# Will this change to a Trainium2 kernel pass its check?

The kernel runs 3 model parts in a row (w2v, aftf, olmo1) on the 8 cores of one Trainium2 chip. It is written with Tile and Bass and kept as a source tree under src/, which a build step joins into one file. The check builds it, runs it in the instruction-level simulator with the race detector on, and compares the outputs with a reference. The source before the change passes.

## The change

~~~diff
--- a/src/aftf/mlp.py
+++ b/src/aftf/mlp.py
@@ -10,10 +10,11 @@
     def up(self, i):
         nc, ps = self.env.nc, self.ups()
         for k in range(KT):
-            nc.tensor.matmul(ps[:], self.weights.up.view[:, k, i * P : (i + 1) * P], self.h[:, :, k, :], start=k == 0, stop=k == KT - 1)
+            last = nc.tensor.matmul(ps[:], self.weights.up.view[:, k, i * P : (i + 1) * P], self.h[:, :, k, :], start=k == 0, stop=k == KT - 1)
         nc.scalar.activation(self.hid[:, i, :], ps[:], ACT.Gelu_apprx_tanh, bias=self.b_up[:, i : i + 1])
         if i == HID_TILES - 1:
             self.weights.up.done()
+        return last
     def down(self, m):
         nc, ps = self.env.nc, self.downs()
         for i in range(HID_TILES):
--- a/src/common/stream.py
+++ b/src/common/stream.py
@@ -1,5 +1,7 @@
+from concourse import mybir
 from src.common.arena import SLOTS
 from src.common.base import BF16, P
+WAIT = mybir.DependencyInfo(mybir.DependencyClass.Sync, mybir.DependencyReason.DATA)
 SLOT = 4096
 class Block:
     def __init__(self, stream, srcs):
@@ -11,14 +13,17 @@
         return one
     def done(self):
         self.stream.release(self)
-def fetch(env, sem, tile, transfers, queue=None):
+def fetch(env, sem, tile, transfers, queue=None, behind=None):
     with env.tc.tile_critical(name="fetch", done={(sem, 16 * len(transfers)): [tile]}):
+        if behind is not None:
+            env.tc.add_manual_dep(env.tc.active_crit_inst, behind.ins.name, WAIT, reason="gate of the stream")
         for dst, src in transfers:
             (queue or env.nc.sync).dma_start(dst, src).then_inc(sem, 16)
 class Stream:
     def __init__(self, env, slots):
         self.env, self.slots, self.blocks, self.loaded, self.freed = env, slots, [], 0, 0
         self.sems = [env.tc.alloc_semaphore(f"slot{i}") for i in range(SLOTS)]
+        self.gate, self.paused = None, False
     def plan(self, loads):
         new = [Block(self, src if isinstance(src, list) else [src]) for src in loads]
         self.blocks += new
@@ -31,12 +36,22 @@
                 _, k, n = src.shape
                 block.views.append(slot[:, at : at + k * n].rearrange("p (k n) -> p k n", k=k))
                 at += k * n
-            fetch(self.env, self.sems[self.loaded % SLOTS], slot, list(zip(block.views, block.srcs)))
+            fetch(self.env, self.sems[self.loaded % SLOTS], slot, list(zip(block.views, block.srcs)), behind=self.gate)
             self.loaded += 1
     def release(self, block):
         block.over = True
         while self.freed < len(self.blocks) and self.blocks[self.freed].over:
             self.freed += 1
+        if not self.paused:
+            self.fill(self.freed + SLOTS)
+    def pause(self):
+        self.paused = True
+    def more(self, count, gate):
+        self.gate = gate
+        assert self.loaded + count <= self.freed + SLOTS
+        self.fill(self.loaded + count)
+    def resume(self, gate):
+        self.paused, self.gate = False, gate
         self.fill(self.freed + SLOTS)
 def row_tiles(w):
     return w[:, :].rearrange("(k p) n -> p k n", p=P)
--- a/src/olmo1/glu.py
+++ b/src/olmo1/glu.py
@@ -10,7 +10,7 @@
         for side in range(2):
             ps, w = banks[side](), blocks[i // 2 * 2 + side].view
             for k in range(KT2):
-                nc.tensor.matmul(ps[:], w[:, k, c], h[:, k, :], start=k == 0, stop=k == KT2 - 1)
+                last = nc.tensor.matmul(ps[:], w[:, k, c], h[:, k, :], start=k == 0, stop=k == KT2 - 1)
             sides.append(ps)
         silu = silus()
         nc.scalar.activation(silu[:], sides[0][:], ACT.Silu)
@@ -18,7 +18,7 @@
         if i % 2:
             blocks[i - 1].done()
             blocks[i].done()
-        between.get(i, lambda: None)()
+        between.get(i, lambda last: None)(last)
     return out
 def down_product(env, blocks, hid, part, t):
     nc = env.nc
--- a/src/schedule.py
+++ b/src/schedule.py
@@ -58,11 +58,11 @@
         env.cols.load(env, env.hold, 7, "rest", aftf_config.VECTORS + olmo1_config.VECTORS, env.nc.gpsimd)
         held["near"] = Near(env, side)
         held["rows"] = own.load_rows(env, side)
-    attend(env, more_loads, lambda: held["near"].exponentials(), w2v, lands.mix)
+    attend(env, more_loads, w2v, lands.mix)
     env.cols.turn(env, "w2v")
     env.cols.turn(env, "rest")
     near = held["near"]
-    near.turn()
+    near.exponentials()
     tail = arena.space("work")
     z = tail.tile([P, KT, OWN], F32, "w2v_z")
     h2 = tail.tile([P, KT, OWN], BF16, "w2v_h2")
@@ -83,6 +83,7 @@
     mlp(range(0, FULL), every, wide_hids, (0, 1, 2), True).run()
     own.add_bias(env, z)
     mlp(range(FULL, 8), NEXT, hids[NEXT.stop], (0, 1, 2), False).run()
+    env.stream.pause()
     rest = mlp(range(FULL, 8), REST, hids[REST.stop], (0, 1), True)
     output.add_up(env, acc, z, y, NEXT)
     x, a = y[:, :, NEXT], tail.over()
@@ -93,7 +94,9 @@
     norm.mean()
     norm.variance(load, then=tables.GELU)
     aftf_own.gather_norm(env, norm, h, lands.h1)
-    rest.step(10)
+    rest.step(4)
+    near.turn()
+    rest.step(6)
     f = Features(env, a.over(), aftf, lands.h1, near.turned)
     f.keys()
     f.values()
@@ -114,7 +117,8 @@
     flat = "p k t -> p (k t)"
     env.links.gather([(lands.h2[:].rearrange("p r k t -> p r (k t)"), o.h[:].rearrange(flat))], "R p f -> S p R f")
     m = SharedMlp(env, o.space.over(), aftf, lands.h2, env.cols["aftf_b_mup"])
-    for i in range(aftf_config.HID_TILES):
+    env.stream.more(5, m.up(0))
+    for i in range(1, aftf_config.HID_TILES):
         m.up(i)
     for i in range(KT):
         m.down(i)
@@ -133,7 +137,7 @@
     def load_residual():
         held["res"] = finish.residual(env, space, lands.y1)
         env.nc.sync.dma_start(env.outs[1][:, :], lands.y1)
-    hid = glu.hidden(env, space, olmo1.glu, h, {0: send_y1, 1: send_y0, 4: load_residual})
+    hid = glu.hidden(env, space, olmo1.glu, h, {0: lambda _: send_y1(), 1: lambda _: send_y0(), 2: env.stream.resume, 4: lambda _: load_residual()})
     env.links.store(held["sent"], [(env.outs[0][:, :], lands.y0)])
     return space, hid, held["res"]
 def last_part(env, weights, lands, state):
--- a/src/w2v/attend.py
+++ b/src/w2v/attend.py
@@ -1,12 +1,13 @@
 from src.common import tables
 from src.common.base import BF16, CORES, P
+from src.common.warm import warm
 from src.w2v.config import OWN
 from src.w2v.entry import Entry
 from src.w2v.maxima import Maxima
 from src.w2v.mixing import Mixing
 from src.w2v.qkv import Heads, Projection
 PROJECT = [
-    *(("T", 2), ("Q", 0, 0), ("K", 0, 0), ("V", 0, 0), ("T", 3), ("T", 4), ("T", 5), ("Q", 0, 1), ("K", 0, 1), ("V", 0, 1)),
+    *(("Q", 0, 0), ("K", 0, 0), ("V", 0, 0), ("T", 2), ("T", 3), ("T", 4), ("T", 5), ("Q", 0, 1), ("K", 0, 1), ("V", 0, 1)),
     *(("T", 6), ("M", 2), ("T", 7), ("M", 2), ("Q", 1, 0), ("M", 2), ("K", 1, 0), ("M", 2), ("V", 1, 0), ("M", 1), ("T", 8), ("M", 1)),
     *(("R", 0, 0), ("T", 9), ("M", 2), ("M", 2), ("Q", 1, 1), ("M", 2), ("K", 1, 1), ("M", 2), ("M", 2), ("V", 1, 1)),
 ]
@@ -20,10 +21,11 @@
     *(("E", 1, 0, 3), ("E", 1, 0, 4), ("E", 1, 1, 0), ("S", 1, 0), ("E", 1, 1, 1), ("F", 1, 0), ("S", 1, 1), ("E", 1, 1, 2), ("F", 1, 1)),
     *(("E", 1, 1, 3), ("E", 1, 1, 4), ("S", 1, 2), ("S", 1, 3), ("F", 1, 2), ("S", 1, 4), ("F", 1, 3), ("F", 1, 4)),
 ]
-def attend(env, more_loads, between, weights, own):
+def attend(env, more_loads, weights, own):
     tables.switch(env, tables.LOGEXP)
     work, ring = env.arena.space("work"), env.arena.space("ring", skip=env.arena.base_of_slot(8))
     entry = Entry(env, ring)
+    warm(env, 7, 4.5)
     entry.load(0, 2)
     env.stream.fill(1)
     entry.load(2, 5)
@@ -63,7 +65,6 @@
     for name in MIX_FIRST:
         step(name)
     mixing.more_banks()
-    between()
     for name in MIX_SECOND:
         step(name)
     env.links.scatter([(own[:], mix[:])], "R p S a -> S p R a")
~~~

## Review

Nothing has been read yet beyond the diff, which touches the weight stream, near.turn and warm; most of the changed orders lie in src/schedule.py. In which order do the first 80 lines of src/schedule.py plan loads, open spaces and run near and attend?

~~~text
$ cat -n src/schedule.py | sed -n '1,80p'
1	from contextlib import ExitStack
2	from src.aftf import config as aftf_config
3	from src.aftf import loads as aftf_loads
4	from src.aftf import own as aftf_own
5	from src.aftf.features import Features
6	from src.aftf.mlp import SharedMlp
7	from src.aftf.near import Near
8	from src.common import tables
9	from src.common.arena import SLOTS, Arena
10	from src.common.base import BF16, ENG, F32, KT, P
11	from src.common.columns import Columns
12	from src.common.consts import Consts
13	from src.common.env import Env
14	from src.common.exchange import session
15	from src.common.lands import FirstLands, LastLands, SecondLands
16	from src.common.mlp import Pass
17	from src.common.project import Accumulators
18	from src.common.rows import to_rows
19	from src.common.stream import SLOT, Stream
20	from src.common.warm import warm
21	from src.olmo1 import config as olmo1_config
22	from src.olmo1 import entry, finish, glu
23	from src.olmo1 import loads as olmo1_loads
24	from src.w2v import config as w2v_config
25	from src.w2v import loads as w2v_loads
26	from src.w2v import output, own
27	from src.w2v.attend import attend
28	from src.w2v.config import FULL, NEXT, OWN, REST
29	def run(tc, ins, outs):
30	    with ExitStack() as st:
31	        env = Env(tc, tc.nc, ins, outs)
32	        env.arena = Arena(st, tc)
33	        env.hold = env.arena.space("hold")
34	        st.enter_context(tc.manual_schedule(engines={ENG.PE, ENG.SP, ENG.Activation, ENG.DVE}))
35	        env.consts, env.cols = Consts(env), Columns()
36	        env.stream = Stream(env, env.arena.space("ring").turns(SLOTS, [P, SLOT], BF16, "slot"))
37	        plan = env.stream.plan
38	        weights = (
39	            w2v_loads.Weights(plan(w2v_loads.loads(ins))),
40	            aftf_loads.Weights(plan(aftf_loads.loads(ins))),
41	            olmo1_loads.Weights(plan(olmo1_loads.loads(ins))),
42	        )
43	        lands = FirstLands(env)
44	        with session(env, lands, 3):
45	            state = first_part(env, weights, lands)
46	        lands = SecondLands(env)
47	        with session(env, lands, 5):
48	            state = second_part(env, weights, lands, state)
49	        lands = LastLands(env)
50	        with session(env, lands, 4):
51	            last_part(env, weights[2], lands, state)
52	def first_part(env, weights, lands):
53	    arena, (w2v, aftf, _) = env.arena, weights
54	    side = arena.space("lands", skip=12 * 1024)
55	    held = {}
56	    def more_loads():
57	        env.cols.load(env, env.hold, 6, "w2v", w2v_config.VECTORS, env.nc.gpsimd)
58	        env.cols.load(env, env.hold, 7, "rest", aftf_config.VECTORS + olmo1_config.VECTORS, env.nc.gpsimd)
59	        held["near"] = Near(env, side)
60	        held["rows"] = own.load_rows(env, side)
61	    attend(env, more_loads, lambda: held["near"].exponentials(), w2v, lands.mix)
62	    env.cols.turn(env, "w2v")
63	    env.cols.turn(env, "rest")
64	    near = held["near"]
65	    near.turn()
66	    tail = arena.space("work")
67	    z = tail.tile([P, KT, OWN], F32, "w2v_z")
68	    h2 = tail.tile([P, KT, OWN], BF16, "w2v_h2")
69	    y = env.hold.tile([P, KT, OWN], BF16, "y0")
70	    every = slice(0, OWN)
71	    hids = {c.stop: tail.turns(4, [P, c.stop - c.start], BF16, f"w2v_hid{c.start}_{c.stop}") for c in (NEXT, REST)}
72	    scratch = tail.over()
73	    zb = scratch.tile([P, KT, OWN], BF16, "w2v_zb")
74	    res = own.residual(env, scratch, *held["rows"])
75	    warm(env, 4, 1.5)
76	    own.out_project(env, w2v.w_o, lands.mix, res, z, zb)
77	    wide_hids = scratch.turns(4, [P, OWN], BF16, "w2v_hid")
78	    own.norm(env, scratch, z, zb, h2)
79	    acc = Accumulators(env, (5, 6, 7), OWN, "w2v_acc")
80	    def mlp(js, cols, hid, banks, release):
~~~

The diff splits rest.step(10) around near.turn in the second half of src/schedule.py. Where do rest.step and near.turned stand in lines 80 to 147?

~~~text
$ cat -n src/schedule.py | sed -n '80,147p'
80	    def mlp(js, cols, hid, banks, release):
81	        ups = arena.banks(banks, [P, cols.stop - cols.start], F32, "w2v_up_ps")
82	        return Pass(env, w2v.mlp, h2[:, :, cols], env.cols["w2v_b_up"], acc, ups, hid, js, cols, release)
83	    mlp(range(0, FULL), every, wide_hids, (0, 1, 2), True).run()
84	    own.add_bias(env, z)
85	    mlp(range(FULL, 8), NEXT, hids[NEXT.stop], (0, 1, 2), False).run()
86	    rest = mlp(range(FULL, 8), REST, hids[REST.stop], (0, 1), True)
87	    output.add_up(env, acc, z, y, NEXT)
88	    x, a = y[:, :, NEXT], tail.over()
89	    load = tables.switch(env, tables.LOGEXP)
90	    norm = aftf_own.first_norm(env, a, x)
91	    h = a.tile([P, KT, 64], BF16, "aftf_h")
92	    mix = a.tile([P, aftf_config.TOKENS], BF16, "aftf_mix")
93	    norm.mean()
94	    norm.variance(load, then=tables.GELU)
95	    aftf_own.gather_norm(env, norm, h, lands.h1)
96	    rest.step(10)
97	    f = Features(env, a.over(), aftf, lands.h1, near.turned)
98	    f.keys()
99	    f.values()
100	    f.gates()
101	    rest.step(2)
102	    f.turns()
103	    rest.step(2)
104	    f.mix(mix[:])
105	    env.links.scatter([(lands.mix1[:], mix[:])], "R p (S a) -> S p R a")
106	    rest.run()
107	    output.add_up(env, acc, z, y, REST)
108	    o = aftf_own.Own(env, a.over(), x, aftf.w_o, lands.mix1)
109	    o.project()
110	    return o, y
111	def second_part(env, weights, lands, state):
112	    (_, aftf, olmo1), (o, y) = weights, state
113	    o.second_norm()
114	    flat = "p k t -> p (k t)"
115	    env.links.gather([(lands.h2[:].rearrange("p r k t -> p r (k t)"), o.h[:].rearrange(flat))], "R p f -> S p R f")
116	    m = SharedMlp(env, o.space.over(), aftf, lands.h2, env.cols["aftf_b_mup"])
117	    for i in range(aftf_config.HID_TILES):
118	        m.up(i)
119	    for i in range(KT):
120	        m.down(i)
121	    m.send(lands.share)
122	    y1 = env.hold.tile([P, KT, 64], BF16, "y1")
123	    m.add_up(lands.share, o.z, y1)
124	    space = env.arena.space("work")
125	    entry.norm_gather(env, space, y1, lands.unit)
126	    h = entry.apply_gain(env, space, lands.unit)
127	    held = {}
128	    def send_y1():
129	        rows = to_rows(env, space, 4, y1[:], 64, "y1")
130	        env.links.gather([(lands.y1, rows[:])], "R t d -> S (R t) d")
131	    def send_y0():
132	        held["sent"] = output.send_rows(env, space, y, lands.y0)
133	    def load_residual():
134	        held["res"] = finish.residual(env, space, lands.y1)
135	        env.nc.sync.dma_start(env.outs[1][:, :], lands.y1)
136	    hid = glu.hidden(env, space, olmo1.glu, h, {0: send_y1, 1: send_y0, 4: load_residual})
137	    env.links.store(held["sent"], [(env.outs[0][:, :], lands.y0)])
138	    return space, hid, held["res"]
139	def last_part(env, weights, lands, state):
140	    space, hid, res = state
141	    parts = [space.tile([P, olmo1_config.WIDTH], BF16, f"part{t}") for t in range(2)]
142	    for t in range(2):
143	        glu.down_product(env, weights.down, hid, parts[t], t)
144	        finish.send_share(env, lands, parts[t], t)
145	    for t in range(2):
146	        finish.add_shares(env, space, lands, res, t)
147	        finish.store(env, lands, t)
~~~

The diff moves both near.exponentials and near.turn, and schedule.py line 7 imports Near from src/aftf/near.py. Which tiles, pools and PSUM banks do these two functions use?

~~~text
$ cat -n src/aftf/near.py | sed -n '1,25p'
1	from src.common.base import ACT, ALU, AX, BF16, F32, P
2	from src.common.stream import fetch
3	from src.aftf.config import TILES, TOKENS
4	class Near:
5	    def __init__(self, env, space):
6	        self.env = env
7	        self.pos = space.tile([P, TILES, TOKENS], BF16, "pos")
8	        self.rows = space.tile([P, TILES, TOKENS], BF16, "near_rows")
9	        self.top = space.tile([P, TILES], F32, "pos_top")
10	        self.turned = env.hold.tile([P, TILES, TOKENS], BF16, "near_t")
11	        src = env.ins["aftf_pos"][:, :].rearrange("(t p) r -> p t r", p=P)
12	        fetch(env, env.tc.alloc_semaphore("pos"), self.pos, [(self.pos[:], src)], env.nc.gpsimd)
13	    def exponentials(self):
14	        nc, near = self.env.nc, self.rows
15	        nc.vector.tensor_reduce(self.top[:], self.pos[:], axis=AX.X, op=ALU.max, negate=True)
16	        for t in range(TILES):
17	            nc.scalar.activation(near[:, t, :], self.pos[:, t, :], ACT.Exp, bias=self.top[:, t : t + 1])
18	        pattern = [[P, TILES], [-1, TOKENS]]
19	        nc.gpsimd.affine_select(near[:], near[:], pattern=pattern, compare_op=ALU.is_ge, fill=0.0, base=0, channel_multiplier=1)
20	    def turn(self):
21	        for r in range(TILES):
22	            ps = self.env.arena.bank(4 + r % 2, [P, TILES, P], BF16, "near_turn")
23	            for t in range(r, TILES):
24	                self.env.nc.tensor.transpose(ps[:, t, :], self.rows[:, t, r * P : (r + 1) * P], self.env.consts.identity[:])
25	            self.env.nc.vector.tensor_copy(self.turned[:, r, r * P :], ps[:, r:, :].rearrange("p t c -> p (t c)"))
~~~

The lines answered placement: near.py line 22 puts near_turn in banks 4 + r % 2, and schedule.py line 79 gives Accumulators banks 5, 6, 7 while rest still runs. Do the accumulators really hold all of bank 5 at the new place of near.turn?

~~~text
$ cat -n src/common/project.py | sed -n '1,19p'
1	from src.common.base import BANK, F32, KT, P
2	class Accumulators:
3	    def __init__(self, env, numbers, n, name):
4	        self.n, self.per = n, BANK // n
5	        assert len(numbers) * self.per >= KT
6	        self.held = [env.arena.bank(b, [P, self.per, n], F32, f"{name}{i}") for i, b in enumerate(numbers)]
7	    def __getitem__(self, m):
8	        return self.held[m // self.per][:, m % self.per, :]
9	    def opens_bank(self, m):
10	        return m % self.per == 0
11	    def drain(self, fn):
12	        for i, bank in enumerate(self.held):
13	            m = slice(i * self.per, min((i + 1) * self.per, KT))
14	            if m.start < KT:
15	                fn(bank[:, : m.stop - m.start, :], m)
16	def project(env, acc, weights, act):
17	    for m in range(KT):
18	        for k in range(KT):
19	            env.nc.tensor.matmul(acc[m], weights(k)[:, m * P : (m + 1) * P], act(k), start=k == 0, stop=k == KT - 1)
~~~

The lines of near.py and schedule.py left open when acc is written and read by rest. Which steps does Pass yield, and where does it write acc?

~~~text
$ cat -n src/common/mlp.py | sed -n '1,47p'
1	from src.common.base import ACT, KT, P
2	from src.common.stream import row_tiles
3	HID = 4096
4	BLOCK = 512
5	TILES = BLOCK // P
6	HID_TILES = HID // P
7	def mlp_loads(w_up, w_down):
8	    up, down, loads = row_tiles(w_up), row_tiles(w_down), []
9	    for j in range(HID // BLOCK):
10	        loads.append(up[:, :, j * BLOCK : (j + 1) * BLOCK])
11	        loads.append(down[:, j * TILES : (j + 1) * TILES, :])
12	    return loads
13	class Pass:
14	    LEAD = 2
15	    def __init__(self, env, blocks, h, b_up, acc, ups, hids, js=range(HID // BLOCK), cols=slice(None), release=True):
16	        self.env, self.blocks, self.h, self.b_up, self.acc, self.cols = env, blocks, h, b_up, acc, cols
17	        self.ups, self.hids, self.release, self.at, self.open = ups, hids, release, 0, {}
18	        self.tiles = [j * TILES + i for j in js for i in range(TILES)]
19	    def left(self):
20	        return len(self.tiles) + self.LEAD - self.at
21	    def step(self, count=1):
22	        for _ in range(min(count, self.left())):
23	            if self.at < len(self.tiles):
24	                self._up(self.tiles[self.at])
25	            if self.at >= self.LEAD:
26	                self._down(self.tiles[self.at - self.LEAD])
27	            self.at += 1
28	    def run(self):
29	        self.step(self.left())
30	        return self
31	    def _up(self, t):
32	        nc, (j, i), ps = self.env.nc, divmod(t, TILES), self.ups()
33	        w = self.blocks[2 * j].view
34	        for k in range(KT):
35	            nc.tensor.matmul(ps[:], w[:, k, i * P : (i + 1) * P], self.h[:, k, :], start=k == 0, stop=k == KT - 1)
36	        hid = self.open[t] = self.hids()
37	        nc.scalar.activation(hid[:], ps[:], ACT.Gelu_apprx_tanh, bias=self.b_up[:, t : t + 1])
38	    def _down(self, t):
39	        nc, (j, i), hid = self.env.nc, divmod(t, TILES), self.open.pop(t)
40	        w = self.blocks[2 * j + 1].view
41	        for m in range(KT):
42	            start = t == 0 and self.acc.opens_bank(m)
43	            out = self.acc[m][:, self.cols]
44	            nc.tensor.matmul(out, w[:, i, m * P : (m + 1) * P], hid[:], start=start, stop=t == HID_TILES - 1, skip_group_check=True)
45	        if self.release and i == TILES - 1:
46	            self.blocks[2 * j].done()
47	            self.blocks[2 * j + 1].done()
~~~

The lines of near.py use TILES and TOKENS from src/aftf/config.py without giving values. What are TILES and TOKENS, so that the banks of the turns are known?

~~~text
$ cat -n src/aftf/config.py | sed -n '1,7p'
1	from src.common.base import P
2	TOKENS = 512
3	TILES = TOKENS // P
4	OWN = 64
5	EPS = 1e-5
6	HID_TILES = 4
7	VECTORS = ["aftf_g_a", "aftf_b_a", "aftf_b_q", "aftf_b_k", "aftf_b_v", "aftf_b_o", "aftf_g_m", "aftf_b_m", "aftf_b_mup", "aftf_b_mdown"]
~~~

schedule.py line 79, project.py lines 4 to 8 and mlp.py lines 41 to 44 give the accumulators bank 5, which rest still writes; config gives four TILES, so near_turn takes bank 5 at r 1 and 3. How does Tile treat a tile placed over a live one?

~~~text
$ grep -rnE 'offset.*(overlap|release|explicit|manual)|overlap.*(tile|release)' docs
(library or docs, not printed)
~~~

The docs search pointed to docs/trainium-docs/programming-models/02-tile.md line 48, on hand-placed tiles that may overlap. What happens to an older tile that is touched after the newer one is written?

~~~text
$ cat -n docs/trainium-docs/programming-models/02-tile.md | sed -n '38,64p'
(library or docs, not printed)
~~~

The Tile page, 02-tile.md line 48, showed that the first write of a tile placed with offset= is held back for the last use of the tiles written before it on its bytes. schedule.py line 79 showed Accumulators taking OWN columns, and project.py divides BANK by them. What are KT and BANK?

~~~text
$ grep -rnE '^(OWN|NEXT|REST|FULL|KT|BANK|TAIL|EVEN|ODD|HEADS?|HALF|P|CORES|ENG|D|B|KIB|TOKENS)\b.*=|^[A-Z_, ]+ = ' src
src/olmo1/config.py:2:TOKENS = 256
src/olmo1/config.py:3:ROW_TILES = TOKENS // P
src/olmo1/config.py:4:WIDTH = 2048
src/olmo1/config.py:6:HID = 1024
src/olmo1/config.py:7:HID_TILES = HID // P
src/olmo1/config.py:8:OWN = 64
src/olmo1/config.py:9:SENDERS = TOKENS // OWN
src/olmo1/config.py:10:EPS = 1e-6
src/olmo1/config.py:11:OUT = 256
src/olmo1/config.py:12:VECTORS = ["olmo1_g_m"]
src/olmo1/loads.py:4:PAIR = 2 * P
src/common/norm.py:22:    HALVES = (slice(0, KT // 2), slice(KT // 2, KT))
src/common/base.py:3:P = 128
src/common/base.py:4:CORES = 8
src/common/base.py:5:D = 1024
src/common/base.py:6:KT = D // P
src/common/base.py:9:ACT = mybir.ActivationFunctionType
src/common/base.py:10:ALU = mybir.AluOpType
src/common/base.py:11:AX = mybir.AxisListType
src/common/base.py:12:ENG = mybir.EngineType
src/common/base.py:13:PSUM = bass.MemoryType.PSUM
src/common/base.py:14:ALL = [list(range(CORES))]
src/common/base.py:15:BANK = 512
src/common/base.py:16:KIB = 1024
src/common/arena.py:4:SLOT_BYTES = 8 * KIB
src/common/arena.py:5:SLOTS = 16
src/common/arena.py:6:ZONES = dict(hold=11 * KIB, lands=24 * KIB + 512, work=44 * KIB, ring=SLOTS * SLOT_BYTES)
src/common/arena.py:7:LIMIT = 207 * KIB + 768
src/common/arena.py:8:ALIGN = 32
src/common/arena.py:9:BANK_BYTES = 2 * KIB
src/common/stream.py:3:SLOT = 4096
src/common/tables.py:2:LOGEXP = "natural_log_exp_and_others"
src/common/tables.py:3:GELU = "gelu_apprx_tanh_and_others"
src/common/tables.py:4:SILU = "silu_and_others"
src/common/tables.py:5:ORDER = mybir.DependencyInfo(mybir.DependencyClass.NoSync, mybir.DependencyReason.DATA)
src/common/mlp.py:3:HID = 4096
src/common/mlp.py:4:BLOCK = 512
src/common/mlp.py:5:TILES = BLOCK // P
src/common/mlp.py:6:HID_TILES = HID // P
src/common/mlp.py:14:    LEAD = 2
(78 lines in all)
~~~

The config lines for w2v have not been read. How many steps of rest remain after 4, by FULL and the columns in src/w2v/config.py?

~~~text
$ cat -n src/w2v/config.py | sed -n '1,19p'
1	from src.common.base import P
2	TOKENS = 1280
3	TILES = TOKENS // P
4	SEG = 640
5	SEGS = TOKENS // SEG
6	SEG_TILES = SEG // P
7	E = 64
8	HEADS = 2
9	SCALE = 0.125
10	EPS = 1e-5
11	CHUNKS = ((0, 2), (2, 5))
12	HALF = SEG // 2
13	TAIL, EVEN, ODD = 32, 64, 64
14	OWN = TAIL + EVEN + ODD
15	REST = slice(0, TAIL + EVEN)
16	NEXT = slice(TAIL + EVEN, OWN)
17	HEAD_ROWS = 1024
18	FULL = 4
19	VECTORS = ["w2v_b_o", "w2v_g_m", "w2v_b_m", "w2v_b_up", "w2v_b_down"]
~~~

The lines showed FULL 4 and OWN 160, so acc 0 holds three column groups of 160 in bank 5. The scheduler's own code has not been read. Where does lib/concourse raise the message about a deadlock?

~~~text
$ grep -rnE '[Dd]eadlock' lib/concourse/tile_scheduler.py
(library or docs, not printed)
~~~

tile_scheduler.py lines 119 to 146 raise the deadlock. near_rows now lives longer above lands plus 12 KiB: do the tiles of FirstLands in src/common/lands.py reach it?

~~~text
$ cat -n src/common/lands.py | sed -n '1,26p'
1	from src.common.base import BF16, CORES, D, KT, P
2	class FirstLands:
3	    def __init__(self, env):
4	        space = env.arena.space("lands")
5	        self.mix = space.tile([P, CORES, 160], BF16, "land_mix")
6	        self.h1 = space.tile([P, CORES, KT, 64], BF16, "land_h1")
7	        self.mix1 = space.tile([P, CORES, 64], BF16, "land_mix1")
8	    def all(self):
9	        return [self.mix[:], self.h1[:], self.mix1[:]]
10	class SecondLands:
11	    def __init__(self, env):
12	        nc, space = env.nc, env.arena.space("lands")
13	        self.h2 = space.tile([P, CORES, KT, 64], BF16, "land_h2")
14	        self.share = space.tile([P, CORES, KT * 64], BF16, "land_share")
15	        self.unit = space.tile([P, CORES, KT, 64], BF16, "land_unit")
16	        self.y0 = nc.dram_tensor("land_y0", [1280, D], BF16)[:, :]
17	        self.y1 = nc.dram_tensor("land_y1", [512, D], BF16)[:, :]
18	    def all(self):
19	        return [self.h2[:], self.share[:], self.unit[:], self.y0, self.y1]
20	class LastLands:
21	    def __init__(self, env):
22	        space = env.arena.space("lands")
23	        self.share = [space.tile([P, CORES, 256], BF16, f"land_share{t}") for t in range(2)]
24	        self.y2 = [space.tile([P, CORES, 256], BF16, f"land_y2_{t}") for t in range(2)]
25	    def all(self):
26	        return [t[:] for t in (*self.share, *self.y2)]
~~~

land_mix 2560, land_h1 8192 and land_mix1 1024 bytes add to 11776, below the 12288 skipped, so lands.py closes that hazard. Does the build stop on the wait of near_turn for the accumulator in bank 5?

## Verdict

1. The change gates the weight stream, adds a warm, reorders PROJECT, and moves near.turn between rest.step(4) and rest.step(6).
2. Bank 5 weighs most: near.py line 22 puts near_turn in banks 4 + r % 2, so r = 1 takes bank 5. schedule.py line 79 places w2v_acc0 there, [P, 3, 160] F32 (project.py line 6). Before, near.turn stood at line 65, ahead of acc. Now acc is live: of 18 steps (16 tiles plus LEAD 2) 14 remain, and mlp.py line 44 writes acc on PE; output.add_up reads it at schedule.py line 107.
3. Tile makes the first write of near_turn wait for the last use of acc0. schedule.py line 34 keeps PE in program order, so the transposes stand ahead of the matmuls they wait for: a cycle, refused as a deadlock.
4. Lands: 11776 bytes end below the 12288 skipped, under near_rows; closed.
5. Open: whether add_manual_dep accepts the gate, what stands ahead on the SP queue, and warm in bank 7. They weigh less than the certain cycle.

Forecast: deadlock.

## The check

~~~text
tile_stack_w2v_aftf_olmo1.py: 37 modules, 1214 lines
E   concourse.bass_interp.DeadlockException: Deadlock detected!
E   Tile near_turn_2073 (needed by I-2074, InstMatmult from src/aftf/near.py:24) is waiting for a slot of tag 'offset=10240 bytes=2048 bufs=1 align_bytes=32' of pool 'banks' (bufs=1); all of that tag's slots are held by w2v_acc0_1304.
E   If the tiles on a line above must be live at the same time, raise bufs= for their tag or give some of them another tag.
E   If tiles on the same bytes must be live at the same time, give one of them other bytes, for example with offset= or a larger ring window.
Core 0 deadlocked waiting for tile slot near_turn_2073 (space=PSUM, bytes=262144, tag=Some("offset=10240 bytes=2048 bufs=1 align_bytes=32_banks_98")) in I-2074
(cores stuck: [0]; every core's waits and its program are in check.log)
1 failed
~~~

## Finding the cause

The check named near_turn_2073 waiting for the 2048 bytes at offset 10240 held by w2v_acc0_1304, the bank 5 cycle that was forecast. A free bank is needed. Which bank does first_norm hold in src/aftf/own.py?

~~~text
$ cat -n src/aftf/own.py | sed -n '1,35p'
1	from src.common import tables
2	from src.common.base import ALU, BF16, F32, KT, P
3	from src.common.norm import FeatureNorm
4	from src.common.project import Accumulators, project
5	from src.aftf.config import EPS, OWN
6	def first_norm(env, space, x):
7	    return FeatureNorm(env, space, 3, x, x, EPS, "aftf_fn", env.cols["aftf_g_a"], env.cols["aftf_b_a"])
8	def gather_norm(env, norm, h, land):
9	    norm.finish(h)
10	    flat = "p k t -> p (k t)"
11	    env.links.gather([(land[:].rearrange("p r k t -> p r (k t)"), h[:].rearrange(flat))], "R p f -> S p R f")
12	class Own:
13	    def __init__(self, env, space, x, w_o, mix):
14	        self.env, self.space, self.w_o, self.own = env, space, w_o, mix
15	        wide = [P, KT, OWN]
16	        self.res, self.z = space.tile(wide, F32, "aftf_res"), space.tile(wide, F32, "aftf_z")
17	        self.zb, self.h = space.tile(wide, BF16, "aftf_zb"), space.tile(wide, BF16, "aftf_h2")
18	        env.nc.gpsimd.tensor_tensor(self.res[:], x, env.cols["aftf_b_o"].unsqueeze(2).broadcast_to(wide), ALU.add)
19	        cols = env.cols
20	        self.norm = FeatureNorm(env, space, 4, self.z[:], self.zb, EPS, "aftf_fn2", cols["aftf_g_m"], cols["aftf_b_m"])
21	    def project(self):
22	        nc = self.env.nc
23	        acc = Accumulators(self.env, (3,), OWN, "aftf_o_ps")
24	        project(self.env, acc, lambda k: self.w_o[k // 4].view[:, k % 4, :], lambda k: self.own[:, k, :])
25	        acc.drain(lambda ps, m: nc.vector.tensor_tensor(self.z[:, m, :], ps, self.res[:, m, :], ALU.add))
26	        nc.scalar.copy(self.zb[:], self.z[:])
27	        for block in self.w_o:
28	            block.done()
29	    def second_norm(self):
30	        cols, wide = self.env.cols, [P, KT, OWN]
31	        load = tables.switch(self.env, tables.LOGEXP)
32	        self.norm.mean()
33	        self.norm.variance(load, then=tables.GELU)
34	        self.norm.finish(self.h)
35	        self.env.nc.gpsimd.tensor_tensor(self.z[:], self.z[:], cols["aftf_b_mdown"].unsqueeze(2).broadcast_to(wide), ALU.add)
~~~

own.py line 7 passes the number 3 to FeatureNorm of src/common/norm.py. Which stat tiles does src/common/norm.py make, and are they read before near.turn?

~~~text
$ cat -n src/common/norm.py | sed -n '20,62p'
20	        return [(mv[:, i, 0:1], rstd[:, i : i + 1]) for i in range(self.pair)]
21	class FeatureNorm:
22	    HALVES = (slice(0, KT // 2), slice(KT // 2, KT))
23	    def __init__(self, env, space, bank, z, zb, eps, name, gain=None, bias=None):
24	        self.env, self.z, self.zb, self.eps, self.n, self.gain, self.bias = env, z, zb, eps, z.shape[2], gain, bias
25	        wide = [P, KT, self.n]
26	        self.c = space.tile(wide, F32, f"{name}_centred")
27	        self.cg = self.c if gain is None else space.tile(wide, F32, f"{name}_gained")
28	        self.sq = space.tile(wide, BF16, f"{name}_square")
29	        self.rstd = space.tile([P, self.n], F32, f"{name}_rstd")
30	        self.stat = lambda what: env.arena.bank(bank, [P, self.n], F32, f"{name}_{what}")
31	    def _average(self, x, what):
32	        out = self.stat(what)
33	        for k in range(KT):
34	            self.env.nc.tensor.matmul(out[:], self.env.consts.mean[:], x[:, k, :], start=k == 0, stop=k == KT - 1)
35	        return out
36	    def _spread(self, row):
37	        return row.unsqueeze(1).broadcast_to([P, KT // 2, self.n])
38	    def mean(self, warm=None):
39	        nc, mean = self.env.nc, self._average(self.zb, "mean")
40	        for half in self.HALVES:
41	            nc.vector.tensor_tensor(self.c[:, half, :], self.z[:, half, :], self._spread(mean[:]), ALU.subtract)
42	            nc.scalar.activation(self.sq[:, half, :], self.c[:, half, :], ACT.Square)
43	        if warm:
44	            warm()
45	        for half in self.HALVES if self.gain is not None else ():
46	            g = self.gain[:, half].unsqueeze(2).broadcast_to([P, KT // 2, self.n])
47	            nc.vector.tensor_tensor(self.cg[:, half, :], self.c[:, half, :], g, ALU.mult)
48	    def variance(self, load=None, then=None):
49	        var = self._average(self.sq, "var")
50	        first, last = inverse_std(self.env, self.rstd[:], var[:], self.eps)
51	        if load is not None:
52	            tables.after(self.env, first, load)
53	        return tables.switch(self.env, then, behind=last) if then else None
54	    def finish(self, out):
55	        nc = self.env.nc
56	        for half in self.HALVES:
57	            nc.vector.tensor_tensor(out[:, half, :], self.cg[:, half, :], self._spread(self.rstd[:]), ALU.mult)
58	        for k in range(KT if self.bias is not None else 0):
59	            if k < KT // 2:
60	                nc.scalar.activation(out[:, k, :], out[:, k, :], ACT.Identity, bias=self.bias[:, k : k + 1])
61	            else:
62	                nc.vector.tensor_scalar(out[:, k, :], out[:, k, :], self.bias[:, k : k + 1], None, ALU.add)
~~~

The printed message named near_turn_2073 and w2v_acc0_1304; the log may name more tiles. Which tiles, slots or instructions does check.log list as waiting or held?

~~~text
$ grep -rnE 'near_turn|w2v_acc|waiting for|held by' check.log
2:Core 0, ins I-2075, InstMatmult from src/aftf/near.py:24 deadlocked waiting for instruction I-2074, InstMatmult from src/aftf/near.py:24 to start in instruction I-2075
3:Core 0, ins I-2076, InstMatmult from src/aftf/near.py:24 deadlocked waiting for instruction I-2075, InstMatmult from src/aftf/near.py:24 to start in instruction I-2076
4:Core 0, ins I-2076, InstMatmult from src/aftf/near.py:24 deadlocked waiting for instruction I-2074, InstMatmult from src/aftf/near.py:24 to start in instruction I-2076
5:Core 0, ins I-2077, InstTensorCopy from src/aftf/near.py:25 deadlocked waiting for instruction I-2075, InstMatmult from src/aftf/near.py:24 to complete in instruction I-2077
6:Core 0, ins I-2077, InstTensorCopy from src/aftf/near.py:25 deadlocked waiting for instruction I-2074, InstMatmult from src/aftf/near.py:24 to complete in instruction I-2077
7:Core 0, ins I-2077, InstTensorCopy from src/aftf/near.py:25 deadlocked waiting for instruction I-2076, InstMatmult from src/aftf/near.py:24 to complete in instruction I-2077
8:Core 0, ins I-2079, InstMatmult from src/aftf/near.py:24 deadlocked waiting for instruction I-2076, InstMatmult from src/aftf/near.py:24 to start in instruction I-2079
9:Core 0, ins I-2080, InstMatmult from src/aftf/near.py:24 deadlocked waiting for instruction I-2079, InstMatmult from src/aftf/near.py:24 to start in instruction I-2080
10:Core 0, ins I-2081, InstTensorCopy from src/aftf/near.py:25 deadlocked waiting for instruction I-2080, InstMatmult from src/aftf/near.py:24 to complete in instruction I-2081
11:Core 0, ins I-2081, InstTensorCopy from src/aftf/near.py:25 deadlocked waiting for instruction I-2079, InstMatmult from src/aftf/near.py:24 to complete in instruction I-2081
12:Core 0, ins I-2081, InstTensorCopy from src/aftf/near.py:25 deadlocked waiting for instruction I-2077, InstTensorCopy from src/aftf/near.py:25 to start in instruction I-2081
13:Core 0, ins I-2083, InstMatmult from src/aftf/near.py:24 deadlocked waiting for instruction I-2080, InstMatmult from src/aftf/near.py:24 to start in instruction I-2083
14:Core 0, ins I-2083, InstMatmult from src/aftf/near.py:24 deadlocked waiting for instruction I-2074, InstMatmult from src/aftf/near.py:24 to start in instruction I-2083
15:Core 0, ins I-2084, InstTensorCopy from src/aftf/near.py:25 deadlocked waiting for instruction I-2083, InstMatmult from src/aftf/near.py:24 to complete in instruction I-2084
16:Core 0, ins I-2084, InstTensorCopy from src/aftf/near.py:25 deadlocked waiting for instruction I-2081, InstTensorCopy from src/aftf/near.py:25 to start in instruction I-2084
17:Core 0, ins I-2084, InstTensorCopy from src/aftf/near.py:25 deadlocked waiting for instruction I-2074, InstMatmult from src/aftf/near.py:24 to start in instruction I-2084
18:Core 0, ins I-2086, InstMatmult from src/common/mlp.py:35 deadlocked waiting for instruction I-2083, InstMatmult from src/aftf/near.py:24 to start in instruction I-2086
[cut]
~~~

The message fixed the bank but printed no lines of the changed schedule. Do lines 80 to 112 of src/schedule.py now show any other PSUM user between rest.step(4) and f.keys?

~~~text
$ cat -n src/schedule.py | sed -n '80,125p'
80	    def mlp(js, cols, hid, banks, release):
81	        ups = arena.banks(banks, [P, cols.stop - cols.start], F32, "w2v_up_ps")
82	        return Pass(env, w2v.mlp, h2[:, :, cols], env.cols["w2v_b_up"], acc, ups, hid, js, cols, release)
83	    mlp(range(0, FULL), every, wide_hids, (0, 1, 2), True).run()
84	    own.add_bias(env, z)
85	    mlp(range(FULL, 8), NEXT, hids[NEXT.stop], (0, 1, 2), False).run()
86	    env.stream.pause()
87	    rest = mlp(range(FULL, 8), REST, hids[REST.stop], (0, 1), True)
88	    output.add_up(env, acc, z, y, NEXT)
89	    x, a = y[:, :, NEXT], tail.over()
90	    load = tables.switch(env, tables.LOGEXP)
91	    norm = aftf_own.first_norm(env, a, x)
92	    h = a.tile([P, KT, 64], BF16, "aftf_h")
93	    mix = a.tile([P, aftf_config.TOKENS], BF16, "aftf_mix")
94	    norm.mean()
95	    norm.variance(load, then=tables.GELU)
96	    aftf_own.gather_norm(env, norm, h, lands.h1)
97	    rest.step(4)
98	    near.turn()
99	    rest.step(6)
100	    f = Features(env, a.over(), aftf, lands.h1, near.turned)
101	    f.keys()
102	    f.values()
103	    f.gates()
104	    rest.step(2)
105	    f.turns()
106	    rest.step(2)
107	    f.mix(mix[:])
108	    env.links.scatter([(lands.mix1[:], mix[:])], "R p (S a) -> S p R a")
109	    rest.run()
110	    output.add_up(env, acc, z, y, REST)
111	    o = aftf_own.Own(env, a.over(), x, aftf.w_o, lands.mix1)
112	    o.project()
113	    return o, y
114	def second_part(env, weights, lands, state):
115	    (_, aftf, olmo1), (o, y) = weights, state
116	    o.second_norm()
117	    flat = "p k t -> p (k t)"
118	    env.links.gather([(lands.h2[:].rearrange("p r k t -> p r (k t)"), o.h[:].rearrange(flat))], "R p f -> S p R f")
119	    m = SharedMlp(env, o.space.over(), aftf, lands.h2, env.cols["aftf_b_mup"])
120	    env.stream.more(5, m.up(0))
121	    for i in range(1, aftf_config.HID_TILES):
122	        m.up(i)
123	    for i in range(KT):
124	        m.down(i)
125	    m.send(lands.share)
~~~

The message says nothing of the gate's order on the sync queue, left open before. Which lines of src/ issue a DMA on nc.sync, and so may stand behind a gated fetch?

~~~text
$ grep -rnE 'nc\.sync|queue|\.pause\(|\.more\(|\.resume' src
src/olmo1/finish.py:5:    eng = env.nc.sync
src/olmo1/finish.py:22:    env.nc.sync.dma_start(dst, land.y2[t][:])
src/schedule.py:86:    env.stream.pause()
src/schedule.py:120:    env.stream.more(5, m.up(0))
src/schedule.py:139:        env.nc.sync.dma_start(env.outs[1][:, :], lands.y1)
src/schedule.py:140:    hid = glu.hidden(env, space, olmo1.glu, h, {0: lambda _: send_y1(), 1: lambda _: send_y0(), 2: env.stream.resume, 4: lambda _: load_residual()})
src/common/stream.py:16:def fetch(env, sem, tile, transfers, queue=None, behind=None):
src/common/stream.py:21:            (queue or env.nc.sync).dma_start(dst, src).then_inc(sem, 16)
src/common/columns.py:6:    def load(self, env, space, bank, group, names, queue):
src/common/columns.py:17:        fetch(env, env.tc.alloc_semaphore(f"cols_{group}"), stage, transfers, queue)
src/w2v/own.py:10:    queue, x, n = env.nc.gpsimd, env.ins["w2v_x"], EVEN + ODD
src/w2v/own.py:11:    pid = queue.partition_id()
src/w2v/own.py:13:    queue.dma_start(rows[:], x[bass.ds(pid * n, n), :])
src/w2v/own.py:15:    queue.dma_start(tail[:], x[bass.ds(pid * TAIL + HEAD_ROWS, TAIL), :])
~~~

The search showed DMAs on nc.sync in stream.py, finish.py and schedule.py line 139, not their order. norm.py line 50 reads the bank 3 variance before near.turn, and schedule.py lines 97 to 101 name no PSUM user but rest, near and keys. Do banks 3 and 4 cure the cycle?

The message names near_turn_2073 waiting for the slot at offset 10240, which is bank 5 of 2048 bytes, held by w2v_acc0_1304. near.py line 22 takes bank 4 + r % 2, so r = 1 lands in bank 5. The change moved near.turn to schedule.py line 98, between rest.step(4) and rest.step(6), while the accumulators of line 79 are live. Their remaining uses, the matmuls of mlp.py line 44 and the add_up of schedule.py line 110, come later. PE keeps program order: check.log line 18 has I-2086 of rest waiting for I-2083 of near.turn to start, and I-2074 waits for acc0. That closes the cycle. Bank 3 is free there, since inverse_std in norm.py line 50 was its last reader.

~~~diff
--- a/src/aftf/near.py
+++ b/src/aftf/near.py
@@ -19,7 +19,7 @@
         nc.gpsimd.affine_select(near[:], near[:], pattern=pattern, compare_op=ALU.is_ge, fill=0.0, base=0, channel_multiplier=1)
     def turn(self):
         for r in range(TILES):
-            ps = self.env.arena.bank(4 + r % 2, [P, TILES, P], BF16, "near_turn")
+            ps = self.env.arena.bank(3 + r % 2, [P, TILES, P], BF16, "near_turn")
             for t in range(r, TILES):
                 self.env.nc.tensor.transpose(ps[:, t, :], self.rows[:, t, r * P : (r + 1) * P], self.env.consts.identity[:])
             self.env.nc.vector.tensor_copy(self.turned[:, r, r * P :], ps[:, r:, :].rearrange("p t c -> p (t c)"))
~~~

The build should get past near_turn, since banks 3 and 4 hold no tile with a later use there, and Features takes them only after the turns. The check likely passes; the gate of the stream on the sync queue remains the least certain part.

~~~text
tile_stack_w2v_aftf_olmo1.py: 37 modules, 1214 lines
Relative error of output 0 in the simulator: 3.455e-03
Relative error of output 1 in the simulator: 4.605e-03
Relative error of output 2 in the simulator: 5.628e-03
1 passed
~~~

## Why

The change moves near.turn in src/schedule.py from before the creation of acc to between rest.step(4) and rest.step(6). There, src/aftf/near.py line 22 still placed near_turn in bank 4 + r % 2, so r = 1 took bank 5, the bank of w2v_acc0. That accumulator still had uses ahead: rest's matmuls of src/common/mlp.py line 44 and the last add_up. Tile's scheduler stopped the build: near_turn_2073 waited for the slot held by w2v_acc0_1304, while check.log shows rest's matmul I-2086 waiting for I-2083 of near.turn to start. The run that changed only the bank, to 3 + r % 2, passed with the rest of the change kept.

In these runs, near_turn failed in a bank whose accumulator had matmuls still to come after the turns, and held where the accumulator came afterwards or lay in other banks.

Read before the verdict: src/schedule.py:1-80, src/schedule.py:80-147, src/aftf/near.py:1-25, src/common/project.py:1-19, src/common/mlp.py:1-47, src/aftf/config.py:1-7, docs/trainium-docs/programming-models/02-tile.md:38-64, src/w2v/config.py:1-19, src/common/lands.py:1-26.
